# Will this change to a Trainium2 kernel pass its check?

The kernel runs 3 model parts in a row (lintf, moonenc, read2) on the 8 cores of one Trainium2 chip. It is written with Tile and Bass and kept as a source tree under src/, which a build step joins into one file. The check builds it, runs it in the instruction-level simulator with the race detector on, and compares the outputs with a reference. The source before the change passes.

## The change

~~~diff
--- a/src/read2/layer.py
+++ b/src/read2/layer.py
@@ -28,5 +28,6 @@
         exchange.to_first(k, cc, ((4,), (t.stA,), t.st), (range(5, 5 + len(t.oA)), t.oA, t.o))
 def finish(k, t, out, idle):
     merge.run(k, t, idle)
-    k.nc.scalar.dma_start(out=out[:, :], in_=t.res[:])
+    for h, queue in enumerate((k.nc.scalar, k.nc.sync)):
+        queue.dma_start(out=out[:, merge.HALF * h:merge.HALF * h + merge.HALF], in_=t.res[h][:])
 
--- a/src/read2/merge.py
+++ b/src/read2/merge.py
@@ -2,7 +2,7 @@
 from src.common import flips, softmax, warm
 from src.common.core import Alu, AX, counts, touch, whole
 from src.read2.config import KT, WIDTH
-BANKS = PSUM["read.merge"]
+BANKS, HALF = PSUM["read.merge"], WIDTH // 2
 def clear(k, t):
     done = {}
     with k.tc.tile_critical(name="read_clear", done=done):
@@ -33,21 +33,22 @@
 def run(k, t, idle):
     nc, done, b = k.nc, {}, k.banks
     with k.tc.tile_critical(name="read_merge", done=done):
-        touch(nc.vector, t.tiny, t.wt, t.all, t.diag, t.res)
-        touch(nc.scalar, t.wt, t.diag, t.res)
+        touch(nc.vector, t.tiny, t.wt, t.all, t.diag, t.res[1])
+        touch(nc.scalar, t.wt, t.diag, t.res[0])
         warm.inline(k, 2, idle)
         weights(k, t)
         for r in range(8):
             nc.tensor.wait_ge((k.e2, k.mm_a)[r % 2], r // 2 + 1)
-            for bank, first, last in ((BANKS[0], 0, 512), (BANKS[1], 512, WIDTH)):
-                put = nc.tensor.matmul(b[bank][:, :last - first], t.diag[:, r, :], t.oA[r // 2][:, r % 2, first:last], start=r == 0, stop=r == 7)
-        put.then_inc(k.mm, 1)
+            for h, bank in enumerate(BANKS):
+                put = nc.tensor.matmul(b[bank][:, :HALF], t.diag[:, r, :], t.oA[r // 2][:, r % 2, HALF * h:HALF * h + HALF], start=r == 0, stop=r == 7)
+                if r == 7:
+                    put.then_inc(k.mm, 1)
         nc.scalar.wait_ge(k.mm, 1)
-        nc.scalar.copy(t.res[:, :512], b[BANKS[0]][:]).then_inc(k.mm_a, 1)
-        nc.vector.wait_ge(k.mm, 1)
-        nc.vector.tensor_copy(t.res[:, 512:], b[BANKS[1]][:, :WIDTH - 512]).then_inc(k.mm_d, 1)
-        counts(done, (k.e0, 1), (k.e1, 1), (k.e2, 4), (k.e3, 1), (k.mm, 1))
-        done[(k.mm_a, 5)] = [t.res, *t.oA, t.stA, t.tiny, t.wt, t.all, t.diag, k.const.ident, b[2], b[BANKS[0]], b[BANKS[1]]]
-        done[(k.mm_d, 1)] = [t.res, b[BANKS[1]]]
+        nc.scalar.copy(t.res[0][:], b[BANKS[0]][:, :HALF]).then_inc(k.mm_a, 1)
+        nc.vector.wait_ge(k.mm, 2)
+        nc.vector.tensor_copy(t.res[1][:], b[BANKS[1]][:, :HALF]).then_inc(k.mm_d, 1)
+        counts(done, (k.e0, 1), (k.e1, 1), (k.e2, 4), (k.e3, 1), (k.mm, 2))
+        done[(k.mm_a, 5)] = [t.res[0], *t.oA, t.stA, t.tiny, t.wt, t.all, t.diag, k.const.ident, b[2], b[BANKS[0]], b[BANKS[1]]]
+        done[(k.mm_d, 1)] = [t.res[1], b[BANKS[1]]]
         whole(done)
 
--- a/src/read2/plan.py
+++ b/src/read2/plan.py
@@ -38,9 +38,9 @@
         ("rstd", "moon", 36256, (128, 1), F32),
         *((f"oA{g}", "live", (2560, 4864, 17952, 20256)[g], (128, 2, 576), BF) for g in range(4)),
         ("stA", "live", 7168, (128, 8, 2), F32),
-        ("res", "mail", 0, (128, 576), BF),
+        ("res0", "mail", 0, (128, 288), BF), ("res1", "mail", 576, (128, 288), BF),
     ])
-    t.oA = [getattr(t, f"oA{g}") for g in range(4)]
+    t.oA, t.res = [getattr(t, f"oA{g}") for g in range(4)], [t.res0, t.res1]
     for name in ("tab", "wide", "last"):
         setattr(t, name, [getattr(t, f"{name}{q}") for q in range(PAIRS)])
     return t
--- a/src/schedule.py
+++ b/src/schedule.py
@@ -60,6 +60,6 @@
     lintf.total(k, lt)
     y0 = lintf.keep_rows(k, lt, 1, y0)
     halves = [(y0[:, 512 * c:512 * c + 512], outs[0][:, 512 * c:512 * c + 512]) for c in range(2)]
-    read2.read_and_share(k, rt, halves, (mt.y1[:], outs[1]), 3)
+    read2.read_and_share(k, rt, halves, (mt.y1[:], outs[1]), 8)
     read2.finish(k, rt, outs[2], 30)
 
~~~

## Review

The diff splits t.res in src/read2/plan.py into res0 and res1 in the region called mail, at offsets 0 and 576. What does this file place in mail beside them, and at which offsets and sizes?

~~~text
$ cat -n src/read2/plan.py | sed -n '1,50p'
1	from src.common.core import BF, F32
2	from src.read2.config import GROUP, GROUPS, PAIRS
3	def place(k):
4	    t = k.arena.place_all("read", [
5	        *((f"tab{q}", "table", 9216 * q, (128, 8, 576), BF) for q in range(PAIRS)),
6	        *((f"wide{q}", "flip", 9216 * q, (128, 4, 1024), BF) for q in range(PAIRS)),
7	        *((f"last{q}", "flip", 9216 * q + 8192, (128, 512), BF) for q in range(PAIRS)),
8	        ("P", "moon", 0, (128, 3, 512), BF),
9	        ("PT", "moon", 3072, (128, 3, 4, 128), BF),
10	        ("acc", "moon", 6144, (128, 576), F32),
11	        ("o", "mail", 0, (128, 576), BF),
12	        ("st", "mail", 1152, (128, 2), F32),
13	        ("diag", "moon", 9600, (128, 8, 128), BF),
14	        ("w_gu", "moon", 16640, (128, 5, 2, 192), BF),
15	        ("w_dn", "moon", 20480, (96, 2, 640), BF),
16	        ("x2", "moon", 23040, (16, 640), BF),
17	        ("sg", "moon", 24320, (128, 192), F32),
18	        ("hid", "moon", 25088, (128, 192), BF),
19	        ("hidT", "moon", 25472, (96, 2, 128), BF),
20	        ("xT", "mail", 1664, (128, 5, 16), BF),
21	        ("xA", "mail", 1856, (128, 8, 5, 16), BF),
22	        ("xK", "moon", 27424, (128, 5, 128), BF),
23	        ("sq", "moon", 28704, (128, 5, 128), BF),
24	        ("yT", "mail", 0, (128, 8, 5, 16), BF),
25	        ("yA", "moon", 31264, (128, 8, 5, 16), BF),
26	        ("z", "moon", 32544, (128, 5, 16), F32),
27	        ("zT", "mail", 1664, (128, 5, 16), BF),
28	        ("hA", "mail", 1856, (128, 8, 5, 16), BF),
29	        ("hf", "moon", 34304, (128, 6, 128), BF),
30	        ("mx", "moon", 35840, (128, GROUPS), F32),
31	        ("sums", "moon", 35904, (128, GROUPS), F32),
32	        ("neg", "moon", 35968, (128, 4), F32),
33	        ("alpha", "moon", 36000, (128, 4), F32),
34	        ("wt", "moon", 36128, (128, 8), F32),
35	        ("all", "moon", 36160, (128, 8), F32),
36	        ("tiny", "moon", 36192, (128, 4), F32),
37	        ("ms", "moon", 36224, (128, 1), F32),
38	        ("rstd", "moon", 36256, (128, 1), F32),
39	        *((f"oA{g}", "live", (2560, 4864, 17952, 20256)[g], (128, 2, 576), BF) for g in range(4)),
40	        ("stA", "live", 7168, (128, 8, 2), F32),
41	        ("res", "mail", 0, (128, 576), BF),
42	    ])
43	    t.oA = [getattr(t, f"oA{g}") for g in range(4)]
44	    for name in ("tab", "wide", "last"):
45	        setattr(t, name, [getattr(t, f"{name}{q}") for q in range(PAIRS)])
46	    return t
47	def mlp_loads(t, ins):
48	    out = []
49	    for j, n in enumerate(("w_gate", "w_up")):
50	        src = ins["read2_" + n]
~~~

Mail bytes 0 to 1152 carry o (line 11) and now res0 and res1, yT (line 24) takes 0 to 1280, and st, xT, zT and others start at 1152 or above. The placement follows from the call k.arena.place_all in src/read2/plan.py line 4. Where are arenas and the mail region defined, and who else in src/ places tiles in mail?

~~~text
$ grep -rnE 'place_all|"mail"|mail' src
src/common/arena.py:6:    "mail": (6400, 3392),
src/common/arena.py:50:    def place_all(self, prefix, rows):
src/common/constants.py:14:    return k.arena.place_all("const", [
src/common/norms.py:3:    return k.arena.place_all("norm", [
src/moonenc/plan.py:13:    return k.arena.place_all("moon", rows + [
src/read2/plan.py:4:    t = k.arena.place_all("read", [
src/read2/plan.py:11:        ("o", "mail", 0, (128, 576), BF),
src/read2/plan.py:12:        ("st", "mail", 1152, (128, 2), F32),
src/read2/plan.py:20:        ("xT", "mail", 1664, (128, 5, 16), BF),
src/read2/plan.py:21:        ("xA", "mail", 1856, (128, 8, 5, 16), BF),
src/read2/plan.py:24:        ("yT", "mail", 0, (128, 8, 5, 16), BF),
src/read2/plan.py:27:        ("zT", "mail", 1664, (128, 5, 16), BF),
src/read2/plan.py:28:        ("hA", "mail", 1856, (128, 8, 5, 16), BF),
src/read2/plan.py:41:        ("res", "mail", 0, (128, 576), BF),
src/lintf/plan.py:3:    t = k.arena.place_all("lintf", [
src/lintf/plan.py:32:        ("mixT", "mail", 0, (128, 8, 6, 16), BF),
src/lintf/plan.py:33:        ("mixA", "mail", 1856, (128, 8, 96), BF),
src/lintf/plan.py:35:        *((f"h2T{c}", "mail", 768 * c, (128, 4, 96), BF) for c in range(2)),
src/lintf/plan.py:37:        ("y0_0", "mail", 0, (96, 416), BF), ("y0_1", "moon", 9984, (96, 608), BF),
~~~

The grep listed mail as a region in src/common/arena.py line 6, and src/lintf/plan.py as the other user of mail (mixT, mixA, h2T0, h2T1, y0_0). How does arena.py place a tile, and what does it do about overlap of two tiles?

~~~text
$ cat -n src/common/arena.py | sed -n '1,80p'
1	from concourse import mybir
2	BF, F32 = mybir.dt.bfloat16, mybir.dt.float32
3	SIZE = {BF: 2, F32: 4}
4	REGIONS = {
5	    "const": (0, 6400),
6	    "mail": (6400, 3392),
7	    "moon": (9792, 66560),
8	    "table": (76352, 55296),
9	    "flip": (131648, 55296),
10	    "live": (186944, 25888),
11	}
12	TOTAL = 212832
13	BANKS, PAIRED = 8, 4
14	PSUM = {
15	    "lintf.flip": (0, 1),
16	    "lintf.sums": (5, 6, 7, 5),
17	    "lintf.qkv": (2, 3), "lintf.heads": 5,
18	    "lintf.rows": 4,
19	    "lintf.scores": 6, "lintf.state": 7,
20	    "lintf.mix": (0, 1, 0),
21	    "lintf.project": (2, 3), "lintf.norm2": (0, 1),
22	    "lintf.up": (0, 1, 2, 3, 4, 5, 6, 7), "lintf.down": (0, 1, 2, 3),
23	    "lintf.finish": 0, "lintf.rest": (1, 6),
24	    "moon.angles": 5, "moon.norm": (7, 5), "moon.k_q": (0, 2), "moon.v": (4, 5), "moon.heads": (3, 6),
25	    "moon.scores": (0, 1),
26	    "moon.rows": 4, "moon.by_token": 7, "moon.weights": (5, 6),
27	    "moon.mix": (7, 0, 2),
28	    "moon.project": 0, "moon.up": (1, 2, 3), "moon.down": 4,
29	    "read.enter": 0, "read.gate": 0, "read.roots": (1, 5), "read.hid": 2, "read.down": (3, 4),
30	    "read.logits": (0, 1, 2, 3), "read.flip": (4, 5), "read.out": (6, 7), "read.merge": (0, 4),
31	    "table": (0, 1, 2, 3),
32	    "idle": 4,
33	}
34	class Arena:
35	    def __init__(self, nc):
36	        self.nc, self.base, self.placed = nc, -(-nc.sbuf_base // 32) * 32, {}
37	        self.slab = nc.sbuf_tensor("slab", [128, TOTAL // 4], F32)
38	        self.slab.__enter__()
39	    def close(self):
40	        self.slab.__exit__(None, None, None)
41	    def place(self, name, region, at, shape, dtype):
42	        first, size = REGIONS[region]
43	        need = SIZE[dtype]
44	        for n in shape[1:]:
45	            need *= n
46	        assert at % 32 == 0 and at + need <= size, f"{name}: {at} + {need} bytes in {region} ({size})"
47	        assert name not in self.placed, name
48	        self.placed[name] = self.nc.alloc_sbuf_tensor_at(name, list(shape), dtype, offset=self.base + first + at)
49	        return self.placed[name]
50	    def place_all(self, prefix, rows):
51	        out = type(prefix, (), {})()
52	        for name, region, at, shape, dtype in rows:
53	            setattr(out, name, self.place(f"{prefix}_{name}", region, at, shape, dtype))
54	        return out
~~~

Placement is static: src/common/arena.py lines 41 to 49 check size, 32-byte alignment and that the name is new, so 576 and 576 bytes at 0 and 576 fit, and overlap with o or yT is left to waits. Bank 4 is both idle and read.merge (lines 30 and 32). What does the last argument of read_and_share, 3 then 8 in the src/schedule.py hunk, control in src/read2/layer.py?

~~~text
$ cat -n src/read2/layer.py | sed -n '1,33p'
1	from src.common import exchange
2	from src.common.core import BF
3	from src.read2 import enter, gate, gather, merge, readout
4	def fold(k, t):
5	    return gate.Fold(k, t)
6	def clear(k, t):
7	    merge.clear(k, t)
8	def enter_and_share(k, t, x):
9	    with exchange.open_(k, 1, t.xA) as cc:
10	        enter.run(k, t, x)
11	        gain = exchange.gather(cc, 0, t.xA[:], t.xT[:], "R p k a -> S p R k a")
12	        exchange.arrived(cc, 0, gain, t.xA)
13	def gate_and_share(k, t):
14	    with exchange.open_(k, 1, t.yA) as cc:
15	        gate.run(k, t)
16	        gain = exchange.scatter(cc, 0, t.yA[:], t.yT[:], "R p S k a -> S p R k a")
17	        exchange.arrived(cc, 0, gain, t.yA)
18	def sum_and_share(k, t):
19	    with exchange.open_(k, 1, t.hA) as cc:
20	        gather.run(k, t)
21	        gain = exchange.gather(cc, 0, t.hA[:], t.zT[:], "R p k a -> S p R k a")
22	        exchange.arrived(cc, 0, gain, t.hA)
23	def read_and_share(k, t, halves, other, idle):
24	    slot, room = (k.nc.dram_tensor(name, [8, 96 * 512], BF) for name in ("slot", "room"))
25	    with exchange.open_(k, 5 + len(t.oA), t.stA, *t.oA, slot, room) as cc:
26	        readout.run(k, t, idle)
27	        exchange.rows_in_pieces(k, cc, 0, slot, halves, other, room)
28	        exchange.to_first(k, cc, ((4,), (t.stA,), t.st), (range(5, 5 + len(t.oA)), t.oA, t.o))
29	def finish(k, t, out, idle):
30	    merge.run(k, t, idle)
31	    k.nc.scalar.dma_start(out=out[:, :], in_=t.res[:])
~~~

The diff shows only parts of src/read2/merge.py; bank pair (0, 4) comes from src/common/arena.py line 30. What do clear and weights in that file do with banks, tiles and the semaphores k.e0 to k.e3, k.mm, k.mm_a and k.mm_d that run waits on or increments?

~~~text
$ cat -n src/read2/merge.py | sed -n '1,53p'
1	from src.common.arena import PSUM
2	from src.common import flips, softmax, warm
3	from src.common.core import Alu, AX, counts, touch, whole
4	from src.read2.config import KT, WIDTH
5	BANKS = PSUM["read.merge"]
6	def clear(k, t):
7	    done = {}
8	    with k.tc.tile_critical(name="read_clear", done=done):
9	        for one in t.oA:
10	            k.nc.gpsimd.memset(one[:], 0.0)
11	        k.nc.gpsimd.memset(t.hf[:, KT - 1:, :], 0.0)
12	        k.nc.gpsimd.memset(t.stA[:], 1.0).then_inc(k.e0, 1)
13	        done[(k.e0, 1)] = [*t.oA, t.stA, t.hf]
14	        whole(done)
15	def weights(k, t):
16	    nc = k.nc
17	    softmax.lowest(k, t.tiny[:, 0:1], t.stA[:, :, 0]).then_inc(k.e0, 1)
18	    nc.scalar.wait_ge(k.e0, 1)
19	    softmax.weights(k, t.wt[:], t.stA[:, :, 0], 1.0, t.tiny[:, 0:1]).then_inc(k.e1, 1)
20	    nc.vector.wait_ge(k.e1, 1)
21	    nc.vector.tensor_tensor(t.all[:], t.wt[:], t.stA[:, :, 1], op=Alu.mult)
22	    nc.vector.drain()
23	    nc.vector.tensor_reduce(t.tiny[:, 1:2], t.all[:], axis=AX.X, op=Alu.add)
24	    nc.vector.drain()
25	    nc.vector.reciprocal(t.tiny[:, 2:3], t.tiny[:, 1:2])
26	    nc.vector.drain()
27	    nc.vector.tensor_scalar(t.all[:], t.wt[:], t.tiny[:, 2:3], None, op0=Alu.mult).then_inc(k.e3, 1)
28	    nc.vector.drain()
29	    nc.scalar.wait_ge(k.e3, 1)
30	    for r in range(0, 8, 2):
31	        flips.gain_out(nc.vector, t.diag[:, r, :], k.const.ident[:], t.all[:, r:r + 1]).then_inc(k.e2, 1)
32	        flips.gain_out(nc.scalar, t.diag[:, r + 1, :], k.const.ident[:], t.all[:, r + 1:r + 2]).then_inc(k.mm_a, 1)
33	def run(k, t, idle):
34	    nc, done, b = k.nc, {}, k.banks
35	    with k.tc.tile_critical(name="read_merge", done=done):
36	        touch(nc.vector, t.tiny, t.wt, t.all, t.diag, t.res)
37	        touch(nc.scalar, t.wt, t.diag, t.res)
38	        warm.inline(k, 2, idle)
39	        weights(k, t)
40	        for r in range(8):
41	            nc.tensor.wait_ge((k.e2, k.mm_a)[r % 2], r // 2 + 1)
42	            for bank, first, last in ((BANKS[0], 0, 512), (BANKS[1], 512, WIDTH)):
43	                put = nc.tensor.matmul(b[bank][:, :last - first], t.diag[:, r, :], t.oA[r // 2][:, r % 2, first:last], start=r == 0, stop=r == 7)
44	        put.then_inc(k.mm, 1)
45	        nc.scalar.wait_ge(k.mm, 1)
46	        nc.scalar.copy(t.res[:, :512], b[BANKS[0]][:]).then_inc(k.mm_a, 1)
47	        nc.vector.wait_ge(k.mm, 1)
48	        nc.vector.tensor_copy(t.res[:, 512:], b[BANKS[1]][:, :WIDTH - 512]).then_inc(k.mm_d, 1)
49	        counts(done, (k.e0, 1), (k.e1, 1), (k.e2, 4), (k.e3, 1), (k.mm, 1))
50	        done[(k.mm_a, 5)] = [t.res, *t.oA, t.stA, t.tiny, t.wt, t.all, t.diag, k.const.ident, b[2], b[BANKS[0]], b[BANKS[1]]]
51	        done[(k.mm_d, 1)] = [t.res, b[BANKS[1]]]
52	        whole(done)
~~~

Those lines show run releasing oA and diag at mm_a 5, while the diff's scalar copy waits for mm 1, counted by the last bank-0 matmul, which is issued before the last bank-4 matmul. The idle argument goes into readout.run (layer.py line 26). Where are counts, whole, touch, warm.inline and exchange.to_first defined and used, which decide whether that release matters?

~~~text
$ grep -rnE 'def (counts|touch|whole|inline|to_first|rows_in_pieces|open_|idle)|warm\.|from src.common import' src
src/schedule.py:1:from src.common import constants, core, norms, own, stream
src/common/warm.py:1:def inline(k, bank, count, blocks=4):
src/common/core.py:2:from src.common import arena
src/common/core.py:30:def counts(done, *pairs):
src/common/core.py:33:def whole(done):
src/common/core.py:37:def touch(engine, *tensors):
src/common/exchange.py:5:def open_(k, sems, *buffers):
src/common/exchange.py:11:def to_first(k, cc, *sends):
src/common/exchange.py:37:def rows_in_pieces(k, cc, first, slot, pieces, other, room):
src/moonenc/norm.py:2:from src.common import constants, flips, norms, warm
src/moonenc/norm.py:14:        warm.inline(k, PSUM["idle"], idle)
src/moonenc/norm.py:26:    warm.inline(k, PSUM["idle"], 2)
src/moonenc/tail.py:1:from src.common import norms, warm
src/moonenc/tail.py:11:        warm.inline(k, 4, idle)
src/moonenc/layer.py:1:from src.common import exchange
src/moonenc/weigh.py:2:from src.common import softmax
src/moonenc/enter.py:2:from src.common import flips, norms
src/moonenc/scores.py:2:from src.common import flips, softmax, warm
src/moonenc/scores.py:14:    warm.inline(k, 2 * (i % 2), 1)
src/moonenc/prepare.py:1:from src.common import own
src/moonenc/attend.py:1:from src.common import warm
src/moonenc/attend.py:12:        warm.inline(k, 4, idle)
src/moonenc/attend.py:25:            warm.inline(k, weigh.UNITS[1], 2)
src/read2/layer.py:1:from src.common import exchange
src/read2/readout.py:2:from src.common import constants, softmax, warm
src/read2/readout.py:104:        warm.inline(k, FLIP[0], idle)
src/read2/merge.py:2:from src.common import flips, softmax, warm
src/read2/merge.py:38:        warm.inline(k, 2, idle)
src/read2/gate.py:2:from src.common import constants, flips, warm
src/read2/gate.py:11:        warm.inline(self.k, PSUM["idle"], 13)
src/read2/enter.py:2:from src.common import flips
src/build.py:3:The modules import each other as usual, by full path: "from src.common.arena import place", "from src.common import arena".
src/lintf/norm1.py:2:from src.common import flips, norms
src/lintf/mix.py:2:from src.common import softmax
src/lintf/layer.py:1:from src.common import exchange
src/lintf/mlp.py:2:from src.common import warm
src/lintf/mlp.py:36:        warm.inline(k, PSUM["lintf.up"][7], idle)
src/lintf/rest.py:1:from src.common import warm
src/lintf/rest.py:21:        warm.inline(k, PSUM["idle"], self.idle)
src/lintf/fold.py:2:from src.common import constants, flips
(48 lines in all)
~~~

The grep showed counts, whole and touch in src/common/core.py lines 30 to 37, and readout.py line 104 warming bank FLIP[0]. The diff's idle 8 reaches that line. Where in the readout does this warming stand, what surrounds bank FLIP[0], and which tile does the readout write last into mail (o, st)?

~~~text
$ cat -n src/read2/readout.py | sed -n '58,125p'
58	def keep(k, t, n):
59	    k.nc.vector.wait_ge(k.flip, n + 1)
60	    if n >= 3:
61	        k.nc.vector.wait_ge(k.pv, n - 2)
62	    k.nc.vector.tensor_copy(t.PT[:, n % 3].rearrange("p v t -> p (v t)"), k.half(FLIP[n % 2])[:, :512]).then_inc(k.flip_d, 1)
63	def read(k, t, n):
64	    q, g, c = n // 2, n % 2, chunk_of(n)
65	    first, final = n == CHUNKS[c], n + 1 == CHUNKS[c + 1]
66	    k.nc.tensor.wait_ge(k.flip_d, n + 1)
67	    if first and c:
68	        k.nc.tensor.wait_ge(k.top, c)
69	    for v in range(4):
70	        for bank, cols in ((OUT[0], slice(0, 512)), (OUT[1], slice(512, WIDTH))):
71	            put = k.nc.tensor.matmul(k.banks[bank][:, :cols.stop - cols.start], t.PT[:, n % 3, v, :], t.tab[q][:, 4 * g + v, cols],
72	                                     start=first and v == 0, stop=final and v == 3)
73	    put.then_inc(k.pv, 1)
74	def total(k, t, c):
75	    nc, new = k.nc, t.sums[:, CHUNKS[c]:CHUNKS[c + 1]]
76	    nc.vector.wait_ge(k.exp, CHUNKS[c + 1])
77	    if c:
78	        nc.vector.wait_ge(k.e0, c)
79	        nc.vector.tensor_reduce(t.tiny[:, c:c + 1], new, axis=AX.X, op=Alu.add)
80	        nc.vector.drain()
81	        put = nc.vector.scalar_tensor_tensor(t.st[:, 1:2], t.st[:, 1:2], t.alpha[:, c:c + 1], t.tiny[:, c:c + 1], op0=Alu.mult, op1=Alu.add)
82	    else:
83	        put = nc.vector.tensor_reduce(t.st[:, 1:2], new, axis=AX.X, op=Alu.add)
84	    if c == len(CHUNKS) - 2:
85	        put = nc.vector.tensor_scalar(t.st[:, 0:1], t.neg[:, c:c + 1], -1.0, None, op0=Alu.mult)
86	    put.then_inc(k.val, 1)
87	def merge(k, t, c):
88	    nc, last = k.nc, c == len(CHUNKS) - 2
89	    nc.vector.wait_ge(k.pv, CHUNKS[c + 1])
90	    for bank, cols in ((OUT[0], slice(0, 512)), (OUT[1], slice(512, WIDTH))):
91	        src, dst = k.banks[bank][:, :cols.stop - cols.start], (t.o if last else t.acc)[:, cols]
92	        if c:
93	            put = nc.vector.scalar_tensor_tensor(dst, t.acc[:, cols], t.alpha[:, c:c + 1], src, op0=Alu.mult, op1=Alu.add)
94	        else:
95	            put = nc.vector.tensor_copy(dst, src)
96	    put.then_inc(k.top, 1)
97	    nc.vector.drain()
98	def run(k, t, idle):
99	    done = {}
100	    with k.tc.tile_critical(name="read_out", done=done):
101	        touch(k.nc.vector, t.xK, t.hf, t.mx, t.neg, t.PT, t.acc, t.o)
102	        touch(k.nc.scalar, t.sq, t.P, t.sums, t.alpha)
103	        touch(k.nc.gpsimd, t.rstd)
104	        warm.inline(k, FLIP[0], idle)
105	        roots.squares(k, t, t.hA[:])
106	        order(k, t)
107	        logits(k, t, 0)
108	        maximum(k, t, 0)
109	        roots.run(k, t, PSUM["read.roots"][1])
110	        for n in range(1, 4):
111	            logits(k, t, n)
112	        maximum(k, t, 1)
113	        negate(k, t, 0)
114	        for n in range(CHUNKS[1], 4):
115	            maximum(k, t, n)
116	        for n in range(GROUPS):
117	            step(k, t, n)
118	        read(k, t, GROUPS - 1)
119	        total(k, t, len(CHUNKS) - 2)
120	        merge(k, t, len(CHUNKS) - 2)
121	        finish(k, t, done)
122	        whole(done)
123	def step(k, t, n):
124	    c, last = chunk_of(n), GROUPS - 1
125	    begins = n and n == CHUNKS[c]
~~~

Whether mm_a 5 may free oA and diag turns on core.py, whose lines 30 to 37 the earlier grep named. What do counts, whole and touch really do with the done map and with the engines?

~~~text
$ cat -n src/common/core.py | sed -n '1,60p'
1	from concourse import mybir
2	from src.common import arena
3	BF, F32 = mybir.dt.bfloat16, mybir.dt.float32
4	Act, Alu, AX = mybir.ActivationFunctionType, mybir.AluOpType, mybir.AxisListType
5	EVENTS = (
6	    "stat", "rsq", "shift", "scaled",
7	    "flip", "flip_a", "flip_d",
8	    "mm", "mm_a", "mm_d",
9	    "low", "exp", "top",
10	    "val", "val_a",
11	    "score", "score_a", "score_d",
12	    "pv", "pv_d", "pv_a",
13	    "e0", "e1", "e2", "e3",
14	)
15	class Core:
16	    def __init__(self, tc):
17	        self.tc, self.nc = tc, tc.nc
18	        nc = self.nc
19	        self.arena = arena.Arena(nc)
20	        self.pairs = [nc.alloc_psum_tensor(f"pair{b}", [128, 1024], F32) for b in range(arena.PAIRED // 2)]
21	        single = [nc.alloc_psum_tensor(f"bank{b}", [128, 512], F32) for b in range(arena.PAIRED, arena.BANKS)]
22	        self.banks = [pair[:, 512 * h:512 * h + 512] for pair in self.pairs for h in range(2)] + [one[:] for one in single]
23	        for name in EVENTS:
24	            setattr(self, name, tc.alloc_semaphore(name))
25	        self.pace = tc.alloc_semaphore("pace")
26	    def half(self, b):
27	        return self.banks[b].bitcast(BF)
28	    def close(self):
29	        self.arena.close()
30	def counts(done, *pairs):
31	    for event, count in pairs:
32	        done.setdefault((event, count), [])
33	def whole(done):
34	    for event, tensors in done.items():
35	        handles = {str(one.name): one for one in (getattr(t, "tensor", t) for t in tensors)}
36	        done[event] = [one[:] for one in handles.values()]
37	def touch(engine, *tensors):
38	    engine.clobber_nop([engine.lower_ap(getattr(t, "tensor", t)[:]) for t in tensors])
~~~

res0 and res1 lie over o (plan.py lines 11 and 41), and o is sent by exchange.to_first (layer.py line 28). From the earlier grep that function is at src/common/exchange.py line 11. What orders the reads of o by that send before the two copies into res0 and res1?

~~~text
$ cat -n src/common/exchange.py | sed -n '1,70p'
1	from concourse import mybir
2	from concourse.replica_groups import get_cc_xor_peer_info
3	CORES = [list(range(8))]
4	BITS = mybir.dt.uint16
5	def open_(k, sems, *buffers):
6	    return k.tc.collective(replica_groups=CORES, shared_outs=[b[:] for b in buffers], sems=sems)
7	def gather(cc, n, into, source, pattern, sent=None):
8	    return cc.remote_dma_broadcast_einops(into, source, remote_sem=cc.sems[n], repeat=pattern, local_sem=cc.sems[sent] if sent else None)
9	def scatter(cc, n, into, source, pattern, sent=None):
10	    return cc.remote_dma_broadcast_einops(into, source, remote_sem=cc.sems[n], rearrange=pattern, local_sem=cc.sems[sent] if sent else None)
11	def to_first(k, cc, *sends):
12	    peers = {}
13	    for arm in k.tc.SwitchCoreId([mybir.EngineType.Pool]):
14	        rank = arm.logical % 8
15	        for r in range(8):
16	            peers[r] = get_cc_xor_peer_info(arm.logical - rank + r, r, node_id_4=arm.node_id_4)
17	        mine = peers[rank]
18	        for sems, buffers, source in sends:
19	            group = 8 // len(buffers)
20	            cc.remote_dma(buffers[rank // group][:, rank % group].bitcast(BITS), source[:].bitcast(BITS), remote_sem=cc.sems[sems[rank // group]],
21	                          pid=mine.peer_pid, routing_id=mine.peer_routing_id, dma_engine_mask=mine.peer_dma_mask)
22	        if rank == 0:
23	            for sems, buffers, _ in sends:
24	                group = 8 // len(buffers)
25	                for g, (n, buffer) in enumerate(zip(sems, buffers)):
26	                    gain = sum(peers[r].peer_dma_mask.bit_count() for r in range(group * g, group * g + group))
27	                    cc.wait_inc(cc.sems[n], gain, acquire=[buffer[:]])
28	def arrived(cc, n, gain, *buffers):
29	    cc.wait_inc(cc.sems[n], gain, acquire=[b[:] for b in buffers])
30	def left(k, cc, n, sends, *sources):
31	    cc.wait_inc(cc.sems[n], sends * k.nc.gpsimd.remote_dma_broadcast_local_sem_inc, acquire_for_writing=[s[:] for s in sources],
32	                block_collective=True)
33	def release(cc, n, *buffers):
34	    return cc.remote_sem_update_broadcast(cc.sems[n], release=[b[:] for b in buffers]).ins.remote_sem_inc()
35	def credited(cc, n, gain):
36	    cc.wait_inc(cc.sems[n], gain, block_collective=True)
37	def rows_in_pieces(k, cc, first, slot, pieces, other, room):
38	    views = [view(slot, source) for source, _ in pieces]
39	    arrived(cc, first, gather(cc, first, views[0], pieces[0][0], "R p n -> S R p n"), slot)
40	    beside = view(room, other[0])
41	    arrived(cc, first + 1, gather(cc, first + 1, beside, other[0], "R p n -> S R p n"), room)
42	    store_rows(k, views[0], pieces[0][1])
43	    credit = release(cc, first + 2, slot)
44	    store_rows(k, beside, other[1])
45	    credited(cc, first + 2, credit)
46	    arrived(cc, first + 3, gather(cc, first + 3, views[1], pieces[1][0], "R p n -> S R p n"), slot)
47	    store_rows(k, views[1], pieces[1][1])
48	def view(slot, source):
49	    rows, width = source.shape
50	    return slot.rearrange("r n -> (r n)")[:8 * rows * width].rearrange("(r p n) -> r p n", r=8, p=rows)
51	def store_rows(k, every, out):
52	    rows = out.rearrange("(i r a) n -> i r a n", i=6, r=8)
53	    for i in range(6):
54	        k.nc.sync.dma_start(out=rows[i], in_=every[:, 16 * i:16 * i + 16, :])
~~~

In exchange.py lines 20 to 21 to_first sends o with no local_sem; on rank 0, line 27 names the buffers whose later accesses wait for the arrivals. core.py lines 37 and 38 show touch is a clobber_nop for one engine. What orders the reads of o before the writes of res0 and res1 is still open: where do the libraries handle remote_dma sources and local_sem?

~~~text
$ grep -rnE 'local_sem|def remote_dma\b|def collective|def tile_critical|def clobber_nop|def wait_inc|acquire_for_writing' lib/concourse
(library or docs, not printed)
~~~

The grep pointed to lib/concourse/tile_rust.pyi line 849, tile_critical. What does it demand of the done map and the entry waits?

~~~text
$ cat -n lib/concourse/tile_rust.pyi | sed -n '849,928p'
(library or docs, not printed)
~~~

Those stub lines gave only the signature of tile_critical, not the rules. Still open are how done counts order later users of oA and whether each engine's touch waits for the earlier reads of o. What do the docs lines say about done, clobber_nop and entry waits of a critical section?

~~~text
$ grep -rnE 'done=|done\[|`done`|clobber_nop|without `?local_sem|completion semaphore' docs
(library or docs, not printed)
~~~

The docs grep pointed to docs/trainium-docs/programming-models/02-tile.md lines 118 to 170: Tile puts no waits between the instructions of a section body, a tile listed at more than one key counts as done once every one of those values has come, and a write that no operand shows is named by clobber_nop ahead of it on the same engine. It did not show the full entry rule. Question for the run: do the two touches of res0 and res1 and the early mm_a 5 release hold?

## Verdict

1. The change splits res into res0 and res1, divides the matmul columns 288 and 288 over banks 0 and 4, counts mm to 2, adds an output DMA on sync and raises the readout's idle from 3 to 8.
2. Memory: mail 0 to 1152 holds o (plan.py:11); res0 is 0 to 576, res1 576 to 1152, below st at 1152. The send of o has no local_sem (exchange.py:20). Formerly both engines touched res; now scalar touches res0 and vector res1, each its own writer. The exact entry rule was not read; likely closed.
3. mm: the tensor engine increments it after bank 0's last matmul, then bank 4's. Scalar waits for 1 and reads bank 0; vector waits for 2 and reads bank 4. Closed by the diff's order.
4. Release: mm_a 5 (merge.py:32, four gain_out calls, plus one copy) can now precede bank 4's last matmul, which reads oA and diag. The hunk shows finish as the last call; the rest of schedule.py was not read, so this stays open, likely harmless.
5. Output: res0 is listed at mm_a 5, res1 at mm_d 1, each the count of its copy. Sync's stores (exchange.py:54) stand ahead, and nothing read makes them wait on merge.
6. Idle: readout.py:104 changes a count on bank 4; gate.py:11 uses 13. Likely safe.
The heaviest risk is step 2; it likely holds.

Forecast: passes.

## The check

~~~text
tile_stack_lintf_moonenc_read2.py: 48 modules, 2051 lines
Relative error of output 0 in the simulator: 2.978e-03
Relative error of output 1 in the simulator: 3.473e-03
Relative error of output 2 in the simulator: 1.051e-02
1 passed
~~~

## What the pass rests on

The run answered that both touches and the early release hold well enough to pass: the check passed with output 2 at a relative error of 1.051e-02, though it does not show why. The diff makes vector wait for mm 2 before it reads bank 4. Does the kernel still pass if that wait accepts mm 1, the increment after bank 0's last matmul?

In src/read2/merge.py the tensor engine increments mm after its last matmul into bank 0 and again after its last matmul into bank 4. The vector wait for mm 2 orders the copy from bank 4 into res1 after that second matmul. With mm 1 the vector engine may read bank 4 while the r = 7 matmul still accumulates there, because the first increment covers nothing issued after it. The race detector should report RaceCondition on bank 4 between that matmul and the vector copy.

~~~diff
--- a/src/read2/merge.py
+++ b/src/read2/merge.py
@@ -45,7 +45,7 @@
                     put.then_inc(k.mm, 1)
         nc.scalar.wait_ge(k.mm, 1)
         nc.scalar.copy(t.res[0][:], b[BANKS[0]][:, :HALF]).then_inc(k.mm_a, 1)
-        nc.vector.wait_ge(k.mm, 2)
+        nc.vector.wait_ge(k.mm, 1)
         nc.vector.tensor_copy(t.res[1][:], b[BANKS[1]][:, :HALF]).then_inc(k.mm_d, 1)
         counts(done, (k.e0, 1), (k.e1, 1), (k.e2, 4), (k.e3, 1), (k.mm, 2))
         done[(k.mm_a, 5)] = [t.res[0], *t.oA, t.stA, t.tiny, t.wt, t.all, t.diag, k.const.ident, b[2], b[BANKS[0]], b[BANKS[1]]]
~~~

~~~text
tile_stack_lintf_moonenc_read2.py: 48 modules, 2051 lines
E   concourse.bass_interp.WorkerRaceCondition: Worker process crashed during simulation: 2 (exit code 1), 3 (exit code 1), 4 (exit code 1), 5 (exit code 1), 6 (exit code 1), 7 (exit code 1), 8 (exit code 1)
E   Worker 2 raised bass_rust.PsumBankConflict: PSUM bank conflict (core 1): DVE READ(bank4) and the earlier PE WRITE(bank4) both use PSUM bank 4, partitions 0-31, and nothing orders them: the earlier instruction is PE instruction #1574 and engine DVE is only synchronized with PE instructions through #1573. Two engines may not access one 2048-byte PSUM bank within the same 32-partition quadrant at the same time, reads included and whether or not their bytes overlap (here partitions 0-127 on PE and 0-127 on DVE): the bank is one single-ported RAM per partition and the hardware does not arbitrate. On trn2 the NEFF runs to completion and NRT reports TRAINIUM_NC_ERROR_TYPE_PSUM_COLLISION (NRT_EXEC_COMPLETED_WITH_ERR, code 1004), a colliding read can return corrupted data and a colliding Activation or DVE write is mostly dropped; measured for every pairing of a PE write, an Activation read or write and a DVE read or write in one block, clean across quadrants and across banks. Order the two with a semaphore wait, or put them on different banks. (neuron-cc's scheduler fences such pairs, in 
E   Prior Instruction I-5051 :  PE Matmult out=[dt.float32@bank4_set:[[512, 128], [1, 288]]] in=[dt.bfloat16@timed_kernel/read_oA3_256_set+864:[[1152, 128], [1, 288]], dt.bfloat16@timed_kernel/read_diag_227_set+896:[[1024, 128], [1, 128]]] start_tensor_calc=False stop_tensor_calc=True tile_size=(128, 128) tile_position=(0, 0)  update:S[mm]++1 layer=timed_kernel
E   Current Instruction I-5055 : DVE TensorCopy wait:S[DMAHOSTGEN1_88]>=112 out=[dt.bfloat16@timed_kernel/read_res1_259_set:[[288, 128], [1, 288]]] in=[dt.float32@bank4_set:[[512, 128], [1, 288]]]  update:S[mm_d]++1 layer=timed_kernel
E   Prior WRITE AP: PhysicalAccessPattern(ap=[[512, 128], [1, 288]], offset=0, dtype=dt.float32, dynamic_ap_info=None, memref='bank4', memsetref='bank4_set', shape_register=None, bass_ap=None)
E   Current READ AP: PhysicalAccessPattern(ap=[[512, 128], [1, 288]], offset=0, dtype=dt.float32, dynamic_ap_info=None, memref='bank4', memsetref='bank4_set', shape_register=None, bass_ap=None)
E   Prior Instruction Traceback:
E     File "test_sim_stack_lintf_moonenc_read2.py", line 1161, in test_tile_stack_lintf_moonenc_read2
E       _rtest()
E     File "test_sim_stack_lintf_moonenc_read2.py", line 867, in test_tile_stack_lintf_moonenc_read2
E       _ret = tile_stack_lintf_moonenc_read2_kernel(tc, ins, outs)
E     File "src/main.py:13, in tile_stack_lintf_moonenc_read2_kernel
E       schedule__run(tc, ins, outs)
E     File "src/schedule.py:15, in schedule__run
E       schedule__program(k, lt, mt, rt, ins, outs)
E     File "src/schedule.py:64, in schedule__program
E       read2_layer__finish(k, rt, outs[2], 30)
E     File "src/read2/layer.py:30, in read2_layer__finish
E       read2_merge__run(k, t, idle)
E     File "src/read2/merge.py:43, in read2_merge__run
E       put = nc.tensor.matmul(b[bank][:, :read2_merge__HALF], t.diag[:, r, :], t.oA[r // 2][:, r % 2, read2_merge__HALF * h:read2_merge__HALF * h + read2_merge__HALF], start=r == 0, stop=r == 7)
E   Current Instruction Traceback:
E     File "test_sim_stack_lintf_moonenc_read2.py", line 1161, in test_tile_stack_lintf_moonenc_read2
E       _rtest()
E     File "test_sim_stack_lintf_moonenc_read2.py", line 867, in test_tile_stack_lintf_moonenc_read2
E       _ret = tile_stack_lintf_moonenc_read2_kernel(tc, ins, outs)
E     File "src/main.py:13, in tile_stack_lintf_moonenc_read2_kernel
E       schedule__run(tc, ins, outs)
E     File "src/schedule.py:15, in schedule__run
E       schedule__program(k, lt, mt, rt, ins, outs)
E     File "src/schedule.py:64, in schedule__program
E       read2_layer__finish(k, rt, outs[2], 30)
E     File "src/read2/layer.py:30, in read2_layer__finish
E       read2_merge__run(k, t, idle)
E     File "src/read2/merge.py:49, in read2_merge__run
E       nc.vector.tensor_copy(t.res[1][:], b[read2_merge__BANKS[1]][:, :read2_merge__HALF]).then_inc(k.mm_d, 1)
E   (The other workers' errors are in this exception's `raised`, and on stderr.)
1 failed
~~~

## Why

In src/read2/merge.py the tensor engine increments mm on its last matmul into bank 0 and again on its last into bank 4. The vector engine waits for mm 2 before it copies bank 4 into res1. With that wait at 1, worker 2 raised PsumBankConflict, where the forecast had named RaceCondition: nothing ordered the copy after the last bank-4 matmul; with 2, the check passed. The runs do not isolate the touches of res0 and res1, the release at mm_a 5, the output DMA on sync or the idle count of 8. In these runs, the copy from bank 4 held when its wait needed the increment on the last matmul into that bank, and failed when an earlier matmul's increment sufficed.

Read before the verdict: src/read2/plan.py:1-50, src/common/arena.py:1-80, src/read2/layer.py:1-33, src/read2/merge.py:1-53, src/read2/readout.py:58-125, src/common/core.py:1-60, src/common/exchange.py:1-70, lib/concourse/tile_rust.pyi:849-928.
